# Will this change to a Trainium2 kernel pass its check?

The kernel runs 3 model parts in a row (beit, dsv2, gptneo) on the 8 cores of one Trainium2 chip. It is written with Tile and Bass and kept as a source tree under src/, which a build step joins into one file. The check builds it, runs it in the instruction-level simulator with the race detector on, and compares the outputs with a reference. The source before the change passes.

## The change

~~~diff
--- a/src/beit/stages.py
+++ b/src/beit/stages.py
@@ -60,12 +60,12 @@
         scatter(cc, 0, t.mixr[:], t.mixT[:], "R p (S c) -> S p R c")
         own_rows(k)
         vectors(k)
-        dsv2.tables(k)
-        dsv2.diagonals(k)
+        dsv2.fold_query(k)
         done = {}
         with tc.tile_critical(name="beit_out", done=done):
             nc.sync.wait_ge(s.pe, 1)
-            k.load(done, "beit.wdn", "dsv2.lift")
+            k.load(done, "beit.wdn", "dsv2.wg2")
+            warm(nc, arena, c, 6, 8)
             at = out_proj.project(nc, arena, c, t, s)
             warm(nc, arena, c, 6, 8)
             at = out_proj.norm(nc, arena, c, t, s, at)
@@ -75,14 +75,14 @@
                                  c.cols_a, c.eps6, *[arena.banks[i] for i in (0, 2, 3, 4, 5, 6, 7)]])
         for p, (dst, src) in enumerate(zip(mlp.landing(t), (t.hs0, t.hs1, t.hs2, t.hs3))):
             gather(cc, (1, 2, 13, 14)[p], flat(dst), src[:].rearrange("p k c -> p (k c)"), hold=p == 3)
+        dsv2.tables(k)
         dsv2.fold_own(k)
-        dsv2.fold_query(k)
         gather(cc, 12, k.d.wkv[:], k.d.wkvs[:])
         done = {}
         with tc.tile_critical(name="beit_mlp", done=done):
             nc.sync.wait_ge(s.pe, 1)
             k.load(done, "dsv2.wg0", "dsv2.wg0")
-            warm(nc, arena, c, 6, 3)
+            warm(nc, arena, c, 6, 6)
             at = mlp.up(nc, arena, c, t, s)
             done[(s.pe, at[0])] = [t.wup[:], *[x[:] for x in mlp.landing(t)]]
             at = mlp.down(nc, arena, t, s, at)
--- a/src/common/order.py
+++ b/src/common/order.py
@@ -2,10 +2,10 @@
     "beit.x0", "beit.x1", "beit.x2", "beit.x3", "beit.wq", "beit.wk", "beit.wv", "beit.hank0", "beit.hank1",
     "dsv2.wqr", "beit.wo", "beit.wup",
     "beit.bor", "beit.lsr", "dsv2.cos", "dsv2.sin", "dsv2.grow",
-    "beit.wdn", "dsv2.lift",
+    "beit.wdn", "dsv2.lift", "dsv2.wg2",
     "dsv2.wg0",
-    "gptneo.k0", "gptneo.k1", "dsv2.wo", "dsv2.wu0",
-    "dsv2.wg2", "dsv2.wu2", "dsv2.wg1", "dsv2.wu1", "dsv2.sg1", "dsv2.su1", "dsv2.wd0", "dsv2.wd1", "dsv2.wd2", "dsv2.wd3",
+    "gptneo.k0", "gptneo.k1", "dsv2.wo", "dsv2.wu0", "dsv2.wu2",
+    "dsv2.wg1", "dsv2.wu1", "dsv2.sg1", "dsv2.su1", "dsv2.wd0", "dsv2.wd1", "dsv2.wd2", "dsv2.wd3",
     "gptneo.wq", "gptneo.wk", "gptneo.wv", "gptneo.v0", "gptneo.v1", "gptneo.wo",
 )
 NUMBER = {name: n for n, name in enumerate(ORDER)}
--- a/src/dsv2/plan.py
+++ b/src/dsv2/plan.py
@@ -10,8 +10,8 @@
     "dsv2.wg": ("gate", 0, [128, 16, 880], BF16),
     "dsv2.wu": ("up", 0, [128, 16, 880], BF16),
     "dsv2.wd": ("down", 0, [128, 7, 2048], BF16),
-    "dsv2.diag": ("act", 2048, [128, 16, 128], BF16),
-    "dsv2.down": ("act", 6144, [128, 2, 128], BF16),
+    "dsv2.half": ("act", 2048, [128, 3, 384], F32),
+    "dsv2.halfo": ("act", 2048, [128, 576], F32),
     "dsv2.gown": ("const", 9984, [128, 2], F32),
     "dsv2.qtab": ("const", 3200, [128, 384], F32),
     "dsv2.cs": ("const", 4736, [128, 3, 128], BF16),
--- a/src/dsv2/stages.py
+++ b/src/dsv2/stages.py
@@ -15,7 +15,8 @@
         done = {}
         with tc.tile_critical(name="dsv2_entry", done=done):
             nc.sync.wait_ge(s.pe, 3)
-            k.load(done, "gptneo.k0", "dsv2.wu0")
+            k.load(done, "gptneo.k0", "dsv2.wu2")
+            warm(nc, arena, c, 4, 8)
             at = latents.norm(nc, arena, c, t, s)
             query.piece(nc, arena, t, 0)
             query.piece(nc, arena, t, 1)
@@ -26,7 +27,7 @@
             done[(s.dve, at[2])] = [arena.banks[3][:]]
             at = query.last_piece(nc, arena, t, s, at)
             settle(done, s, at, [t.wqc, t.latn, t.ktmp, t.krot, t.kcs, t.small, t.hT, t.rall, t.rq, t.qn, t.qr, t.qtab,
-                                 c.eye, c.ones32, c.cols_b, c.eps6, *[arena.banks[i] for i in (1, 2, 4, 7)]])
+                                 c.eye, c.ones, c.ones32, c.cols_b, c.eps6, *[arena.banks[i] for i in (1, 2, 4, 7)]])
         gather(cc, 2, beit.flat(t.lat), t.lsrc[:].rearrange("p k c -> p (k c)"))
         beit.rows(k)
         done = {}
@@ -61,7 +62,7 @@
     done = {}
     with tc.tile_critical(name="dsv2_up", done=done):
         nc.sync.wait_ge(s.pe, 1)
-        k.load(done, "dsv2.wg2", "gptneo.wo")
+        k.load(done, "dsv2.wg1", "gptneo.wo")
         warm(nc, arena, c, 7, 8)
         at = hidden.up(nc, arena, c, t, s)
         settle(done, s, at, [t.xg0, t.xg1, t.wg, t.wu, t.ssall, t.rst, t.rstg, t.gates, t.t1, t.t2, t.sil, t.hid, c.ones, c.eye, c.ones32,
--- a/src/dsv2/start.py
+++ b/src/dsv2/start.py
@@ -3,23 +3,19 @@
 def fold_own(k):
     s, t, done = k.s, k.d, {}
     with k.tc.tile_critical(name="dsv2_fold", done=done):
-        at = weights.fold_own(k.nc, k.arena, k.c, t, s, k.on_dve, (0, 0, 0, 0))
-        settle(done, s, at, [t.gown, t.down, t.wkvo, t.wkvs, k.c.eye, k.c.cols_b, k.arena.banks[3], k.arena.banks[7]])
-def diagonals(k):
-    s, t, done = k.s, k.d, {}
-    with k.tc.tile_critical(name="dsv2_diag", done=done):
-        at = weights.diagonals(k.nc, k.c, t, s)
-        settle(done, s, at, [t.diag, k.c.eye, k.c.cols_b])
+        at = weights.fold_own(k.nc, k.c, t, s, k.on_dve)
+        settle(done, s, at, [t.gown, t.halfo, t.wkvo, t.wkvs, k.c.cols_b])
 def fold_query(k):
     s, t, done = k.s, k.d, {}
     with k.tc.tile_critical(name="dsv2_fold_q", done=done):
-        at = weights.fold_query(k.nc, k.arena, k.c, t, s)
-        settle(done, s, at, [t.diag, t.wqr, t.wqc, *[k.arena.banks[i] for i in (0, 1, 2, 6)]])
+        at = weights.fold_query(k.nc, k.c, t, s)
+        settle(done, s, at, [t.half, t.wqr, t.wqc, k.c.cols_b])
 def tables(k):
     s, t, done = k.s, k.d, {}
     with k.tc.tile_critical(name="dsv2_tables", done=done):
         at = weights.tables(k.nc, k.arena, k.c, t, s, config.SCALE, k.on_dve)
-        settle(done, s, at, [t.cs, t.cst, t.kcs, t.tab, t.town, t.grow, t.gates, t.qtab, k.c.eye, k.c.ones, k.arena.banks[1], k.arena.banks[7]])
+        settle(done, s, at, [t.cs, t.cst, t.kcs, t.tab, t.town, t.grow, t.gates, t.qtab, k.c.eye, k.c.ones,
+                             *[k.arena.banks[i] for i in (1, 6, 7)]])
 def landing(k):
     return [k.d.hT[:, p, :, :, :] for p in range(4)]
 
--- a/src/dsv2/weights.py
+++ b/src/dsv2/weights.py
@@ -2,58 +2,49 @@
 from concourse import mybir
 from src.common.consts import first_column
 from src.common.order import NUMBER
-from src.common.pe import accumulate, empty, turn
+from src.common.pe import turn
+from src.common.warm import warm
 from src.common.sems import RING
 ALU = mybir.AluOpType
 ACT = mybir.ActivationFunctionType
-def diagonals(nc, c, t, s):
+def fold_query(nc, c, t, s):
     g = first_column("dsv2_g_a")
-    for j in range(16):
-        d = nc.scalar.activation(t.diag[:, j, :], c.eye[:], ACT.Copy, scale=c.cols_b[:, g + j:g + j + 1])
-    d.then_inc(s.act, 1)
-    return 0, 1, 0, 0
-def fold_query(nc, arena, c, t, s):
     load = NUMBER["dsv2.wqr"]
-    nc.tensor.wait_ge(s.ring[load % RING], 16 * (load // RING + 1))
+    for engine in (nc.scalar, nc.vector):
+        engine.wait_ge(s.ring[load % RING], 16 * (load // RING + 1))
     for k in range(8):
-        out = arena.bank((0, 2, 1, 6)[k % 4], 384)
-        if k >= 4:
-            nc.tensor.wait_ge((s.act, s.dve)[k % 2], k // 2 - 1)
-        nc.tensor.matmul(out, t.diag[:, k, :], t.wqr[:, k, :], start=True, stop=False)
-        nc.tensor.matmul(out, t.diag[:, 8 + k, :], t.wqr[:, 8 + k, :], start=False, stop=True).then_inc(s.pe, 1)
-        (nc.scalar, nc.vector)[k % 2].wait_ge(s.pe, k + 1)
-        empty(nc, s, k % 2 == 0, t.wqc[:, k, :].rearrange("p (h c) -> p h c", h=2)[:, :, 0:192], out.rearrange("p (h c) -> p h c", h=2))
+        half = t.half[:, k % 3, :]
+        if k >= 3:
+            nc.scalar.wait_ge(s.dve, k - 2)
+        nc.scalar.activation(half, t.wqr[:, k, :], ACT.Copy, scale=c.cols_b[:, g + k:g + k + 1]).then_inc(s.act, 1)
+        nc.vector.wait_ge(s.act, k + 1)
+        nc.vector.scalar_tensor_tensor(t.wqc[:, k, :].rearrange("p (h c) -> p h c", h=2)[:, :, 0:192],
+                                       t.wqr[:, 8 + k, :].rearrange("p (h c) -> p h c", h=2), c.cols_b[:, g + 8 + k:g + 9 + k],
+                                       half.rearrange("p (h c) -> p h c", h=2), ALU.mult, ALU.add).then_inc(s.dve, 1)
     w = t.wqc[:, :, :].rearrange("p k (h c) -> p k h c", h=2)
-    nc.vector.wait_ge(s.act, 4)
-    nc.vector.wait_ge(s.dve, 4)
+    nc.vector.wait_ge(s.dve, 8)
     nc.vector.tensor_copy(w[:, :, :, 192:224], w[:, :, :, 160:192])
     nc.vector.tensor_copy(w[:, :, :, 224:256], w[:, :, :, 128:160]).then_inc(s.dve, 1)
-    return 8, 4, 5, 0
-def fold_own(nc, arena, c, t, s, pid, at):
-    pe, act, dve, pool = at
+    return 0, 8, 9, 0
+def fold_own(nc, c, t, s, pid):
     g = first_column("dsv2_g_a")
     gains = c.cols_b[:, g:g + 16].rearrange("p (n k) -> p n k", n=2)
     nc.vector.tensor_copy(t.gown[:].unsqueeze(2), gains[:, :, bass.ds(pid, 1)]).then_inc(s.dve, 1)
-    nc.vector.wait_ge(s.dve, dve + 1)
-    for n in range(2):
-        last = nc.vector.tensor_scalar(t.down[:, n, :], c.eye[:], t.gown[:, n:n + 1], None, ALU.mult)
-    last.then_inc(s.dve, 1)
-    nc.tensor.wait_ge(s.own, 32)
-    nc.tensor.wait_ge(s.dve, dve + 2)
-    for bank, cols in ((7, slice(0, 512)), (3, slice(512, 576))):
-        out = arena.bank(bank, cols.stop - cols.start)
-        accumulate(nc, out, ((t.down[:, n, :], t.wkvo[:, n, cols]) for n in range(2))).then_inc(s.pe, 1)
-    nc.scalar.wait_ge(s.pe, pe + 1)
-    empty(nc, s, True, t.wkvs[:, 0:512], arena.bank(7))
-    nc.vector.wait_ge(s.pe, pe + 2)
-    empty(nc, s, False, t.wkvs[:, 512:576], arena.bank(3, 64))
-    return pe + 2, act + 1, dve + 3, pool
+    for engine in (nc.scalar, nc.vector):
+        engine.wait_ge(s.own, 32)
+    nc.scalar.wait_ge(s.dve, 1)
+    nc.scalar.activation(t.halfo[:], t.wkvo[:, 0, :], ACT.Copy, scale=t.gown[:, 0:1]).then_inc(s.act, 1)
+    nc.vector.wait_ge(s.dve, 1)
+    nc.vector.wait_ge(s.act, 1)
+    nc.vector.scalar_tensor_tensor(t.wkvs[:], t.wkvo[:, 1, :], t.gown[:, 1:2], t.halfo[:], ALU.mult, ALU.add).then_inc(s.dve, 1)
+    return 0, 1, 2, 0
 def tables(nc, arena, c, t, s, scale, pid):
     for name, engine in (("grow", nc.tensor), ("cos", nc.vector), ("sin", nc.vector)):
         load = NUMBER["dsv2." + name]
         engine.wait_ge(s.ring[load % RING], 16 * (load // RING + 1))
     gates = arena.bank(1, 384)
     nc.tensor.matmul(gates, c.ones[0:1, :], t.grow[:], start=True, stop=True).then_inc(s.pe, 1)
+    warm(nc, arena, c, 6, 3)
     cos, sin = (t.cst[:, n, :].rearrange("p (i c) -> p i c", i=3) for n in range(2))
     nc.vector.tensor_copy(t.cs[:, :, 0:64].rearrange("p i (d c) -> p i d c", d=2), cos.unsqueeze(2).broadcast_to([128, 3, 2, 32]))
     nc.vector.tensor_copy(t.cs[:, :, 96:128], sin)
@@ -62,6 +53,7 @@
     out = arena.bank16(7)
     nc.tensor.wait_ge(s.dve, 1)
     turn(nc, out, (t.cs[:, i, :] for i in range(3)), c.eye).then_inc(s.pe, 1)
+    warm(nc, arena, c, 6, 8)
     nc.vector.wait_ge(s.pe, 1)
     nc.vector.tensor_copy(t.gates[:, 0, :], gates)
     nc.vector.tensor_copy(t.gates[0:64, 1, :], gates[0:64, :])
~~~

## Review

The change replaces matmul folds by engine arithmetic, moves dsv2.wg2 earlier in the load order and moves tables later. What does src/beit/stages.py hold around these calls, in full order?

~~~text
$ cat -n src/beit/stages.py | sed -n '1,80p'
1	from src.beit import attention as mix
2	from src.beit import finish, loads, mlp, norm_in, out_proj, qkv
3	from src.common import consts, stream
4	from src.common.exchange import EVERY, gather, scatter
5	from src.common.sems import settle
6	from src.common.warm import warm
7	from src.dsv2 import loads as dsv2_loads
8	from src.dsv2 import start as dsv2
9	def flat(x):
10	    return x[:].rearrange("p r k c -> p r (k c)")
11	def start(k):
12	    nc, c, s, t, d = k.nc, k.c, k.s, k.b, k.d
13	    nc.scalar.preload_act_table_set("natural_log_exp_and_others")
14	    done = {}
15	    with k.tc.tile_critical(name="loads_in", done=done):
16	        k.load(done, "beit.x0", "beit.hank1")
17	        k.on_sp = nc.sync.partition_id()
18	    with k.tc.tile_critical(name="pid_dve", done={(s.dve, 1): []}):
19	        k.on_dve = nc.vector.partition_id()
20	        nc.vector.nop().then_inc(s.dve, 1)
21	    consts.build(nc, c)
22	    done = {}
23	    with k.tc.tile_critical(name="own", done=done):
24	        out_proj.choose(nc, c, t, s, k.on_dve)
25	        done[(s.dve, 2)] = [t.sel[:], c.eye[:]]
26	        k.pid = nc.gpsimd.partition_id()
27	        nc.gpsimd.nop().then_inc(s.pool, 1)
28	        done[(s.pool, 1)] = []
29	def vectors(k):
30	    arena, c, s, t, done = k.arena, k.c, k.s, k.b, {}
31	    with k.tc.tile_critical(name="beit_vec", done=done):
32	        at = out_proj.vectors(k.nc, arena, c, t, s)
33	        settle(done, s, at, [t.lsa, t.lsr, t.bls, c.cols_a, c.ones, arena.banks[3]])
34	def own_rows(k):
35	    t, done = k.b, {}
36	    with k.tc.tile_critical(name="beit_own", done=done):
37	        out_proj.own_rows(k.nc, k.arena, t).then_inc(k.s.pe, 1)
38	        done[(k.s.pe, 1)] = [t.sel[:], t.x[:], k.arena.banks[5][:]]
39	def attention(k):
40	    nc, tc, arena, c, s, t = k.nc, k.tc, k.arena, k.c, k.s, k.b
41	    done = {}
42	    with tc.tile_critical(name="beit_in", done=done):
43	        nc.sync.wait_ge(s.pe, 1)
44	        sp = k.load(done, "dsv2.wqr", "dsv2.wqr")
45	        sp = stream.own(nc, s, done, dsv2_loads.own_tiles(k.d, k.ins, k.on_sp), k.d.wkvo, sp)
46	        k.load(done, "beit.wo", "dsv2.grow", sp)
47	        warm(nc, arena, c, 5, 12)
48	        consts.load_first(nc, c, s, k.ins)
49	        consts.load_columns(nc, c, s, k.ins)
50	        at = norm_in.run(nc, arena, c, t, s)
51	        done.update({(s.dve, at[2] + 1): [c.cols_a[:]], (s.dve, at[2] + 3): [c.cols_b[:]]})
52	        at = qkv.run(nc, arena, c, t, s, at)
53	        at = mix.run(nc, arena, c, t, s, at)
54	        settle(done, s, at, [t.x, t.h, t.hT, t.stats, t.aggr, t.small, t.wq, t.wk, t.wv, t.qT, t.kT, t.v, t.p, t.pt, t.mixT, t.hank,
55	                             t.gb, c.eye, c.flip, c.ones, c.first, c.rows_a, c.rows_b, c.eps6, *arena.banks])
56	def feed_forward(k):
57	    nc, tc, arena, c, s, t = k.nc, k.tc, k.arena, k.c, k.s, k.b
58	    land = [t.mixr, *mlp.landing(t), t.yall0, t.yall1, t.yall2, t.yall3, k.d.hT, k.d.rall, k.d.wkv]
59	    with tc.collective(replica_groups=EVERY, shared_outs=[x[:] for x in land], sems=15) as cc:
60	        scatter(cc, 0, t.mixr[:], t.mixT[:], "R p (S c) -> S p R c")
61	        own_rows(k)
62	        vectors(k)
63	        dsv2.tables(k)
64	        dsv2.diagonals(k)
65	        done = {}
66	        with tc.tile_critical(name="beit_out", done=done):
67	            nc.sync.wait_ge(s.pe, 1)
68	            k.load(done, "beit.wdn", "dsv2.lift")
69	            at = out_proj.project(nc, arena, c, t, s)
70	            warm(nc, arena, c, 6, 8)
71	            at = out_proj.norm(nc, arena, c, t, s, at)
72	            done.update({(s.act, at[1] - 1): [t.hs0[:]], (s.dve, at[2] - 1): [t.hs1[:]], (s.act, at[1]): [t.hs2[:]], (s.dve, at[2]): [t.hs3[:]]})
73	            at = out_proj.turn_residual(nc, arena, c, t, s, at)
74	            settle(done, s, at, [t.mixr, t.wo, t.lsa, t.bor, t.x1, t.stats, t.aggr, t.small, t.hn, t.x1bT, t.bls, c.eye, c.eye32, c.halves, c.ones,
75	                                 c.cols_a, c.eps6, *[arena.banks[i] for i in (0, 2, 3, 4, 5, 6, 7)]])
76	        for p, (dst, src) in enumerate(zip(mlp.landing(t), (t.hs0, t.hs1, t.hs2, t.hs3))):
77	            gather(cc, (1, 2, 13, 14)[p], flat(dst), src[:].rearrange("p k c -> p (k c)"), hold=p == 3)
78	        dsv2.fold_own(k)
79	        dsv2.fold_query(k)
80	        gather(cc, 12, k.d.wkv[:], k.d.wkvs[:])
~~~

Lines 63-80 show tables and diagonals before beit_out, and both folds after the four gathers. Which files of src/ exist, so that the load stream, the arena and the semaphores can be followed?

~~~text
$ wc -l src/*
    1 src/NAME
   33 src/beit/attention.py
    3 src/beit/config.py
   53 src/beit/finish.py
   17 src/beit/loads.py
   46 src/beit/mlp.py
   47 src/beit/norm_in.py
   88 src/beit/out_proj.py
   59 src/beit/plan.py
   46 src/beit/qkv.py
  115 src/beit/stages.py
  206 src/build.py
   36 src/common/arena.py
   65 src/common/consts.py
   13 src/common/counts.py
   12 src/common/exchange.py
    6 src/common/norms.py
   11 src/common/order.py
   16 src/common/pe.py
   12 src/common/sems.py
   82 src/common/softmax.py
   18 src/common/stream.py
    3 src/common/warm.py
   34 src/dsv2/attention.py
    4 src/dsv2/config.py
   39 src/dsv2/down.py
   56 src/dsv2/experts.py
   23 src/dsv2/finish.py
   45 src/dsv2/latents.py
   25 src/dsv2/lift.py
   25 src/dsv2/loads.py
   50 src/dsv2/out_proj.py
   76 src/dsv2/plan.py
   29 src/dsv2/query.py
  111 src/dsv2/stages.py
   24 src/dsv2/start.py
   78 src/dsv2/weights.py
   41 src/gptneo/attention.py
    1 src/gptneo/config.py
   10 src/gptneo/loads.py
   28 src/gptneo/norm.py
   28 src/gptneo/out_proj.py
   30 src/gptneo/plan.py
   31 src/gptneo/qkv.py
   70 src/gptneo/stages.py
   15 src/gptneo/weights.py
    6 src/main.py
   48 src/schedule.py
   12 src/shards.py
 1927 total
~~~

The file list gives 49 entries. Hazards to settle are memory overlap, ring counts and critical order. How does src/common/stream.py issue a load?

~~~text
$ cat -n src/common/stream.py | sed -n '1,18p'
1	from src.common.order import NUMBER, ORDER
2	from src.common.sems import RING
3	def issue(nc, s, loads, done, first, last, at=0):
4	    numbers = range(NUMBER[first], NUMBER[last] + 1)
5	    for i, n in enumerate(numbers):
6	        dst, src, tensor = loads[ORDER[n]]
7	        if n >= RING:
8	            nc.sync.wait_ge(s.ring[n % RING], 16 * (n // RING))
9	        nc.sync.dma_start(dst, src).then_inc(s.ring[n % RING], 16)
10	        nc.sync.nop().then_inc(s.sp, 1)
11	        done[(s.sp, at + i + 1)] = [tensor[:]]
12	    return at + len(numbers)
13	def own(nc, s, done, pairs, tensor, at):
14	    for dst, src in pairs:
15	        nc.sync.dma_start(dst, src).then_inc(s.own, 16)
16	    nc.sync.nop().then_inc(s.sp, 1)
17	    done[(s.sp, at + 1)] = [tensor[:]]
18	    return at + 1
~~~

stream.py waits for the ring predecessor. Where does src/dsv2/plan.py place wg and the tiles of the act region?

~~~text
$ cat -n src/dsv2/plan.py | sed -n '1,76p'
1	from src.common.arena import BF16, F32
2	TABLE = {
3	    "dsv2.wqr": ("raw", 0, [128, 16, 384], BF16),
4	    "dsv2.wkv": ("raw", 12288, [128, 8, 576], BF16),
5	    "dsv2.wkvo": ("raw", 21504, [128, 2, 576], BF16),
6	    "dsv2.wkvs": ("raw", 23808, [128, 576], BF16),
7	    "dsv2.wqc": ("attn", 0, [128, 8, 512], BF16),
8	    "dsv2.lift": ("attn", 17408, [128, 4, 512], BF16),
9	    "dsv2.wo": ("attn", 21504, [128, 16, 256], BF16),
10	    "dsv2.wg": ("gate", 0, [128, 16, 880], BF16),
11	    "dsv2.wu": ("up", 0, [128, 16, 880], BF16),
12	    "dsv2.wd": ("down", 0, [128, 7, 2048], BF16),
13	    "dsv2.diag": ("act", 2048, [128, 16, 128], BF16),
14	    "dsv2.down": ("act", 6144, [128, 2, 128], BF16),
15	    "dsv2.gown": ("const", 9984, [128, 2], F32),
16	    "dsv2.qtab": ("const", 3200, [128, 384], F32),
17	    "dsv2.cs": ("const", 4736, [128, 3, 128], BF16),
18	    "dsv2.kcs": ("const", 5504, [64, 128], BF16),
19	    "dsv2.cst": ("const", 7296, [128, 2, 96], BF16),
20	    "dsv2.tab": ("const", 7680, [128, 384], BF16),
21	    "dsv2.town": ("const", 8448, [128, 64], BF16),
22	    "dsv2.grow": ("const", 8960, [1, 384], BF16),
23	    "dsv2.gates": ("const", 5760, [128, 2, 384], BF16),
24	    "dsv2.lsrc": ("const", 7296, [128, 5, 64], BF16),
25	    "dsv2.latn": ("const", 7936, [64, 512], BF16),
26	    "dsv2.krot": ("const", 8960, [64, 2, 64], BF16),
27	    "dsv2.ktmp": ("const", 9216, [64, 2, 64], F32),
28	    "dsv2.small": ("const", 9728, [128, 64], F32),
29	    "dsv2.hT": ("attn", 8192, [128, 4, 8, 2, 64], BF16),
30	    "dsv2.rall": ("act", 0, [1, 8, 64], F32),
31	    "dsv2.rq": ("act", 2048, [128, 384], F32),
32	    "dsv2.lat": ("early", 8192, [128, 8, 5, 64], BF16),
33	    "dsv2.mix0": ("early", 13312, [128, 8, 384], BF16),
34	    "dsv2.mix1": ("early", 19456, [128, 8, 384], BF16),
35	    "dsv2.resid": ("early", 25600, [128, 6, 2, 64], BF16),
36	    "dsv2.qn": ("early", 27648, [128, 2, 384], BF16),
37	    "dsv2.qr": ("early", 29184, [128, 2, 384], BF16),
38	    "dsv2.kn": ("early", 30720, [128, 2, 384], BF16),
39	    "dsv2.v": ("early", 32256, [128, 3, 256], BF16),
40	    "dsv2.pt": ("early", 33792, [128, 2, 3, 384], BF16),
41	    "dsv2.p": ("early", 38400, [128, 3, 384], BF16),
42	    "dsv2.latv": ("act", 2048, [128, 4, 384], BF16),
43	    "dsv2.mixs0": ("act", 5120, [128, 384], BF16),
44	    "dsv2.mixs1": ("act", 5888, [128, 384], BF16),
45	    "dsv2.x2T": ("raw", 24576, [128, 2, 384], F32),
46	    "dsv2.residg": ("act", 6656, [128, 2, 384], BF16),
47	    "dsv2.xgs0": ("early", 35328, [128, 192], BF16),
48	    "dsv2.xgs1": ("early", 35712, [128, 192], BF16),
49	    "dsv2.xgs2": ("early", 36096, [128, 384], BF16),
50	    "dsv2.sq": ("early", 36864, [128, 2, 384], BF16),
51	    "dsv2.ssrow": ("early", 38400, [1, 384], F32),
52	    "dsv2.x2n": ("act", 5376, [128, 3, 256], F32),
53	    "dsv2.xg0": ("early", 0, [128, 8, 384], BF16),
54	    "dsv2.xg1": ("early", 6144, [128, 8, 384], BF16),
55	    "dsv2.ssall": ("early", 40960, [8, 384], F32),
56	    "dsv2.rst": ("early", 27648, [128, 384], F32),
57	    "dsv2.rstg": ("early", 29184, [128, 2, 384], F32),
58	    "dsv2.t1": ("early", 32256, [128, 2, 384], F32),
59	    "dsv2.t2": ("early", 35328, [128, 2, 384], F32),
60	    "dsv2.sil": ("early", 38400, [128, 2, 384], BF16),
61	    "dsv2.hid": ("act", 0, [128, 7, 384], BF16),
62	    "dsv2.ysrc0": ("early", 13312, [128, 2048], BF16),
63	    "dsv2.ysrc1": ("early", 17408, [128, 2048], BF16),
64	    "dsv2.ysrc2": ("early", 21504, [128, 2048], BF16),
65	    "dsv2.yall0": ("gate", 0, [128, 8, 256], BF16),
66	    "dsv2.yall1": ("gate", 4096, [128, 8, 256], BF16),
67	    "dsv2.y16all": ("gate", 12288, [128, 8, 256], BF16),
68	    "dsv2.y1all0": ("up", 0, [128, 8, 256], BF16),
69	    "dsv2.y1all1": ("up", 4096, [128, 8, 256], BF16),
70	    "dsv2.y1all2": ("up", 8192, [128, 8, 256], BF16),
71	    "dsv2.four": ("up", 12288, [128, 4, 256], F32),
72	    "dsv2.y16s": ("gate", 22016, [128, 16, 16], BF16),
73	    "dsv2.y1n0": ("gate", 25088, [128, 256], BF16),
74	    "dsv2.y1n1": ("gate", 25600, [128, 256], BF16),
75	    "dsv2.y1n2": ("gate", 26112, [128, 256], BF16),
76	}
~~~

The dsv2 plan gives the act region in which the change puts half and halfo. Which tiles of src/beit/plan.py lie in the act and gate regions at those bytes?

~~~text
$ cat -n src/beit/plan.py | sed -n '1,59p'
1	from src.common.arena import BF16, F32
2	TABLE = {
3	    "beit.wq": ("early", 0, [128, 8, 128], BF16),
4	    "beit.wk": ("early", 2048, [128, 8, 128], BF16),
5	    "beit.wv": ("early", 4096, [128, 8, 128], BF16),
6	    "beit.wo": ("early", 6144, [128, 8, 1024], BF16),
7	    "beit.wup": ("early", 22528, [128, 8, 512], BF16),
8	    "beit.wdn": ("early", 30720, [128, 4, 1024], BF16),
9	    "beit.hank": ("early", 38912, [128, 2, 896], BF16),
10	    "beit.x": ("down", 0, [128, 4, 1024], BF16),
11	    "beit.h": ("down", 8192, [128, 4, 1024], BF16),
12	    "beit.hT": ("down", 16384, [128, 8, 512], BF16),
13	    "beit.qT": ("down", 24576, [128, 512], BF16),
14	    "beit.kT": ("down", 25600, [128, 512], BF16),
15	    "beit.v": ("down", 26624, [128, 4, 128], BF16),
16	    "beit.mixT": ("down", 27648, [128, 512], BF16),
17	    "beit.pt": ("down", 8192, [128, 2, 4, 512], BF16),
18	    "beit.p": ("act", 2048, [128, 3, 512], BF16),
19	    "beit.x1": ("down", 16384, [128, 512], F32),
20	    "beit.hn": ("down", 18432, [128, 512], BF16),
21	    "beit.lsa": ("up", 1024, [128, 512], BF16),
22	    "beit.bor": ("up", 2048, [1, 1024], BF16),
23	    "beit.lsr": ("up", 4096, [1, 1024], BF16),
24	    "beit.hs0": ("act", 8192, [128, 2, 64], BF16),
25	    "beit.hs1": ("act", 8448, [128, 2, 64], BF16),
26	    "beit.hs2": ("act", 8704, [128, 2, 64], BF16),
27	    "beit.hs3": ("act", 8960, [128, 2, 64], BF16),
28	    "beit.x1bT": ("act", 9216, [128, 8, 64], F32),
29	    "beit.hall0": ("up", 10240, [128, 8, 2, 64], BF16),
30	    "beit.hall1": ("up", 12288, [128, 8, 2, 64], BF16),
31	    "beit.hall2": ("up", 14336, [128, 8, 2, 64], BF16),
32	    "beit.hall3": ("up", 16384, [128, 8, 2, 64], BF16),
33	    "beit.yall0": ("up", 18432, [128, 8, 2, 64], BF16),
34	    "beit.yall1": ("up", 20480, [128, 8, 2, 64], BF16),
35	    "beit.yall2": ("up", 22528, [128, 8, 2, 64], BF16),
36	    "beit.yall3": ("up", 24576, [128, 8, 2, 64], BF16),
37	    "beit.mixr": ("up", 26624, [128, 8, 64], BF16),
38	    "beit.ysrc0": ("down", 8192, [128, 8, 2, 64], BF16),
39	    "beit.ysrc1": ("down", 10240, [128, 8, 2, 64], BF16),
40	    "beit.ysrc2": ("down", 12288, [128, 8, 2, 64], BF16),
41	    "beit.ysrc3": ("down", 14336, [128, 8, 2, 64], BF16),
42	    "beit.hid": ("down", 24576, [128, 4, 512], BF16),
43	    "beit.y0p0": ("act", 8192, [128, 2, 64], BF16),
44	    "beit.y0p1": ("act", 8448, [128, 2, 64], BF16),
45	    "beit.y0p2": ("act", 8704, [128, 2, 64], BF16),
46	    "beit.y0p3": ("act", 8960, [128, 2, 64], BF16),
47	    "beit.yrow0": ("act", 8448, [128, 1024], BF16),
48	    "beit.yrow1": ("act", 10496, [128, 1024], BF16),
49	    "beit.yrow2": ("raw", 27648, [128, 1024], BF16),
50	    "beit.yrow3": ("const", 7296, [128, 1024], BF16),
51	    "beit.sq": ("act", 6656, [128, 8, 64], BF16),
52	    "beit.rinv": ("act", 7680, [128, 64], F32),
53	    "beit.sel": ("act", 7168, [128, 4, 64], BF16),
54	    "beit.stats": ("act", 13312, [128, 4, 2, 6], F32),
55	    "beit.aggr": ("act", 13504, [128, 4, 2], F32),
56	    "beit.small": ("act", 13568, [128, 64], F32),
57	    "beit.gb": ("act", 13856, [128, 2, 8], F32),
58	    "beit.bls": ("act", 13824, [128, 8], F32),
59	}
~~~

The act tile half ends at 2048 plus 3*384*4, which is 6656, where beit.sq starts, under sel at 7168; beit.p, rq and halfo share its bytes. The order of loads changes, so a wait that uses NUMBER follows the new number of its load. What ring size and settle rule does src/common/sems.py define?

~~~text
$ cat -n src/common/sems.py | sed -n '1,12p'
1	RING = 24
2	class Sems:
3	    def __init__(self, tc):
4	        self.pe, self.act, self.dve, self.pool, self.sp = (tc.alloc_semaphore(n) for n in ("pe", "act", "dve", "pool", "sp"))
5	        self.own = tc.alloc_semaphore("own")
6	        self.first = tc.alloc_semaphore("first")
7	        self.cols_a, self.cols_b = tc.alloc_semaphore("cols_a"), tc.alloc_semaphore("cols_b")
8	        self.ring = [tc.alloc_semaphore(f"ring{i}") for i in range(RING)]
9	def settle(done, s, at, tensors):
10	    for sem, value in zip((s.pe, s.act, s.dve, s.pool), at):
11	        if value:
12	            done.setdefault((sem, value), []).extend(x[:] for x in tensors)
~~~

RING is 24. In src/dsv2/weights.py, which PE counts follow the trailing warm of tables?

~~~text
$ cat -n src/dsv2/weights.py | sed -n '1,78p'
1	import concourse.bass as bass
2	from concourse import mybir
3	from src.common.consts import first_column
4	from src.common.order import NUMBER
5	from src.common.pe import accumulate, empty, turn
6	from src.common.sems import RING
7	ALU = mybir.AluOpType
8	ACT = mybir.ActivationFunctionType
9	def diagonals(nc, c, t, s):
10	    g = first_column("dsv2_g_a")
11	    for j in range(16):
12	        d = nc.scalar.activation(t.diag[:, j, :], c.eye[:], ACT.Copy, scale=c.cols_b[:, g + j:g + j + 1])
13	    d.then_inc(s.act, 1)
14	    return 0, 1, 0, 0
15	def fold_query(nc, arena, c, t, s):
16	    load = NUMBER["dsv2.wqr"]
17	    nc.tensor.wait_ge(s.ring[load % RING], 16 * (load // RING + 1))
18	    for k in range(8):
19	        out = arena.bank((0, 2, 1, 6)[k % 4], 384)
20	        if k >= 4:
21	            nc.tensor.wait_ge((s.act, s.dve)[k % 2], k // 2 - 1)
22	        nc.tensor.matmul(out, t.diag[:, k, :], t.wqr[:, k, :], start=True, stop=False)
23	        nc.tensor.matmul(out, t.diag[:, 8 + k, :], t.wqr[:, 8 + k, :], start=False, stop=True).then_inc(s.pe, 1)
24	        (nc.scalar, nc.vector)[k % 2].wait_ge(s.pe, k + 1)
25	        empty(nc, s, k % 2 == 0, t.wqc[:, k, :].rearrange("p (h c) -> p h c", h=2)[:, :, 0:192], out.rearrange("p (h c) -> p h c", h=2))
26	    w = t.wqc[:, :, :].rearrange("p k (h c) -> p k h c", h=2)
27	    nc.vector.wait_ge(s.act, 4)
28	    nc.vector.wait_ge(s.dve, 4)
29	    nc.vector.tensor_copy(w[:, :, :, 192:224], w[:, :, :, 160:192])
30	    nc.vector.tensor_copy(w[:, :, :, 224:256], w[:, :, :, 128:160]).then_inc(s.dve, 1)
31	    return 8, 4, 5, 0
32	def fold_own(nc, arena, c, t, s, pid, at):
33	    pe, act, dve, pool = at
34	    g = first_column("dsv2_g_a")
35	    gains = c.cols_b[:, g:g + 16].rearrange("p (n k) -> p n k", n=2)
36	    nc.vector.tensor_copy(t.gown[:].unsqueeze(2), gains[:, :, bass.ds(pid, 1)]).then_inc(s.dve, 1)
37	    nc.vector.wait_ge(s.dve, dve + 1)
38	    for n in range(2):
39	        last = nc.vector.tensor_scalar(t.down[:, n, :], c.eye[:], t.gown[:, n:n + 1], None, ALU.mult)
40	    last.then_inc(s.dve, 1)
41	    nc.tensor.wait_ge(s.own, 32)
42	    nc.tensor.wait_ge(s.dve, dve + 2)
43	    for bank, cols in ((7, slice(0, 512)), (3, slice(512, 576))):
44	        out = arena.bank(bank, cols.stop - cols.start)
45	        accumulate(nc, out, ((t.down[:, n, :], t.wkvo[:, n, cols]) for n in range(2))).then_inc(s.pe, 1)
46	    nc.scalar.wait_ge(s.pe, pe + 1)
47	    empty(nc, s, True, t.wkvs[:, 0:512], arena.bank(7))
48	    nc.vector.wait_ge(s.pe, pe + 2)
49	    empty(nc, s, False, t.wkvs[:, 512:576], arena.bank(3, 64))
50	    return pe + 2, act + 1, dve + 3, pool
51	def tables(nc, arena, c, t, s, scale, pid):
52	    for name, engine in (("grow", nc.tensor), ("cos", nc.vector), ("sin", nc.vector)):
53	        load = NUMBER["dsv2." + name]
54	        engine.wait_ge(s.ring[load % RING], 16 * (load // RING + 1))
55	    gates = arena.bank(1, 384)
56	    nc.tensor.matmul(gates, c.ones[0:1, :], t.grow[:], start=True, stop=True).then_inc(s.pe, 1)
57	    cos, sin = (t.cst[:, n, :].rearrange("p (i c) -> p i c", i=3) for n in range(2))
58	    nc.vector.tensor_copy(t.cs[:, :, 0:64].rearrange("p i (d c) -> p i d c", d=2), cos.unsqueeze(2).broadcast_to([128, 3, 2, 32]))
59	    nc.vector.tensor_copy(t.cs[:, :, 96:128], sin)
60	    nc.vector.tensor_scalar(t.cs[:, :, 64:96], sin, -1.0, None, ALU.mult).then_inc(s.dve, 1)
61	    nc.vector.memset(t.gates[64:128, 1, :], 1.0)
62	    out = arena.bank16(7)
63	    nc.tensor.wait_ge(s.dve, 1)
64	    turn(nc, out, (t.cs[:, i, :] for i in range(3)), c.eye).then_inc(s.pe, 1)
65	    nc.vector.wait_ge(s.pe, 1)
66	    nc.vector.tensor_copy(t.gates[:, 0, :], gates)
67	    nc.vector.tensor_copy(t.gates[0:64, 1, :], gates[0:64, :])
68	    nc.vector.wait_ge(s.pe, 2)
69	    nc.vector.tensor_copy(t.tab[:].rearrange("c (p i) -> c i p", i=3), out[:, 0:384].rearrange("c (i p) -> c i p", i=3)).then_inc(s.dve, 1)
70	    nc.vector.wait_ge(s.dve, 2)
71	    nc.vector.tensor_copy(t.town[:], t.tab[:, bass.ds((pid * 64 + 256) % 384, 64)]).then_inc(s.dve, 1)
72	    nc.tensor.wait_ge(s.dve, 3)
73	    own = arena.bank16(7)[0:64, 384:512]
74	    nc.tensor.transpose(own, t.town[:], c.eye[:]).then_inc(s.pe, 1)
75	    nc.vector.tensor_scalar(t.qtab[:], t.tab[:], scale, None, ALU.mult)
76	    nc.vector.wait_ge(s.pe, 3)
77	    nc.vector.tensor_copy(t.kcs[:], own).then_inc(s.dve, 1)
78	    return 3, 0, 4, 0
~~~

The trailing PE transpose with its third increment follows both warms in tables. What does src/common/warm.py write, read and increment?

~~~text
$ cat -n src/common/warm.py | sed -n '1,3p'
1	def warm(nc, arena, c, bank, n):
2	    for _ in range(n):
3	        nc.tensor.matmul(arena.bank(bank), c.ones[:], c.eye[:].unsqueeze(1).broadcast_to([128, 4, 128]), start=True, stop=True)
~~~

warm increments nothing. In src/dsv2/stages.py, what do dsv2_entry, dsv2_up and the criticals between them use and declare?

~~~text
$ cat -n src/dsv2/stages.py | sed -n '1,75p'
1	from contextlib import contextmanager
2	from src.beit import stages as beit
3	from src.beit.finish import row_tiles as beit_rows
4	from src.common.counts import Counts, finish
5	from src.common.exchange import EVERY, credit, gather, hold, scatter
6	from src.common.sems import settle
7	from src.common.warm import warm
8	from src.dsv2 import attention as mix
9	from src.dsv2.config import HALVES
10	from src.dsv2 import down as out_sums, experts as hidden, finish as total, latents, lift, out_proj, query
11	from src.gptneo import stages as gptneo
12	def attention(k):
13	    nc, tc, arena, c, s, t = k.nc, k.tc, k.arena, k.c, k.s, k.d
14	    with tc.collective(replica_groups=EVERY, shared_outs=[x[:] for x in (t.lat, t.mix0, t.mix1)], sems=3) as cc:
15	        done = {}
16	        with tc.tile_critical(name="dsv2_entry", done=done):
17	            nc.sync.wait_ge(s.pe, 3)
18	            k.load(done, "gptneo.k0", "dsv2.wu0")
19	            at = latents.norm(nc, arena, c, t, s)
20	            query.piece(nc, arena, t, 0)
21	            query.piece(nc, arena, t, 1)
22	            at = latents.turn(nc, arena, c, t, s, at)
23	            done[(s.dve, at[2])] = [t.lsrc[:], arena.banks[0][:], arena.banks[5][:]]
24	            query.piece(nc, arena, t, 2)
25	            at = query.roots(nc, arena, c, t, s, at)
26	            done[(s.dve, at[2])] = [arena.banks[3][:]]
27	            at = query.last_piece(nc, arena, t, s, at)
28	            settle(done, s, at, [t.wqc, t.latn, t.ktmp, t.krot, t.kcs, t.small, t.hT, t.rall, t.rq, t.qn, t.qr, t.qtab,
29	                                 c.eye, c.ones32, c.cols_b, c.eps6, *[arena.banks[i] for i in (1, 2, 4, 7)]])
30	        gather(cc, 2, beit.flat(t.lat), t.lsrc[:].rearrange("p k c -> p (k c)"))
31	        beit.rows(k)
32	        done = {}
33	        with tc.tile_critical(name="dsv2_mix", done=done):
34	            at = lift.run(nc, arena, c, t, s, k.on_dve)
35	            at, first = mix.run(nc, arena, c, t, s, at)
36	            done[(s.act, first)] = [t.mixs0[:]]
37	            settle(done, s, at, [t.lat, t.latv, t.lift, t.kn, t.v, t.qn, t.qr, t.p, t.pt, t.small, t.mixs1, t.hT, t.resid, t.residg,
38	                                 c.eye, c.mask, c.cols_b, *arena.banks])
39	        for h, (dst, src) in enumerate(((t.mix0, t.mixs0), (t.mix1, t.mixs1))):
40	            gather(cc, h, dst[:], src[:])
41	        for h in range(2):
42	            gptneo.keys(k, h)
43	def experts(k):
44	    nc, tc, arena, c, s, t = k.nc, k.tc, k.arena, k.c, k.s, k.d
45	    with tc.collective(replica_groups=EVERY, shared_outs=[x[:] for x in (t.xg0, t.xg1, t.ssall)], sems=4) as cc:
46	        done = {}
47	        with tc.tile_critical(name="dsv2_out", done=done):
48	            warm(nc, arena, c, 3, 3)
49	            at = out_proj.run(nc, arena, c, t, s)
50	            done.update({(s.dve, 1): [t.xgs0[:]], (s.dve, 2): [t.xgs1[:]], (s.dve, 5): [t.xgs2[:]], (s.dve, 7): [t.x2T[:]]})
51	            settle(done, s, at, [t.wo, t.mix0, t.mix1, t.resid, t.residg, t.sq, t.ssrow, c.ones, c.eye, c.cols_b,
52	                                 *[arena.banks[i] for i in (0, 1, 2, 3, 4)]])
53	        for i, tokens in enumerate(HALVES):
54	            gather(cc, i, t.xg0[:, :, tokens], (t.xgs0, t.xgs1)[i][:])
55	        gather(cc, 2, t.xg1[:], t.xgs2[:])
56	        gather(cc, 3, t.ssall[:], t.ssrow[:], "R p c -> S (R p) c")
57	    done = {}
58	    with tc.tile_critical(name="dsv2_x2rows", done=done):
59	        at = total.residual_rows(nc, arena, c, t, s)
60	        settle(done, s, at, [t.x2T, t.x2n, c.eye32, arena.banks[5], arena.banks[6]])
61	    done = {}
62	    with tc.tile_critical(name="dsv2_up", done=done):
63	        nc.sync.wait_ge(s.pe, 1)
64	        k.load(done, "dsv2.wg2", "gptneo.wo")
65	        warm(nc, arena, c, 7, 8)
66	        at = hidden.up(nc, arena, c, t, s)
67	        settle(done, s, at, [t.xg0, t.xg1, t.wg, t.wu, t.ssall, t.rst, t.rstg, t.gates, t.t1, t.t2, t.sil, t.hid, c.ones, c.eye, c.ones32,
68	                             c.eps6, *[arena.banks[i] for i in (0, 1, 2, 3, 4, 7)]])
69	@contextmanager
70	def sums(k):
71	    t, g = k.d, k.g
72	    land = [t.yall0, t.yall1, t.y16all, t.y1all0, t.y1all1, t.y1all2, g.oall]
73	    with k.tc.collective(replica_groups=EVERY, shared_outs=[x[:] for x in land], sems=9) as cc:
74	        yield cc
75	def last_tokens(k, cc):
~~~

wg2 and wu2 now arrive in earlier criticals. Which ring waits in src/dsv2/experts.py cover them, and does one rely on load order?

~~~text
$ cat -n src/dsv2/experts.py | sed -n '1,56p'
1	from concourse import mybir
2	from src.common.norms import inv_root
3	from src.common.order import NUMBER
4	from src.common.sems import RING
5	from src.dsv2.config import HALVES, HID_TILES
6	ALU = mybir.AluOpType
7	ACT = mybir.ActivationFunctionType
8	def half(nc, arena, t, s, w, name, bank, j, m, tokens=slice(0, 384)):
9	    n = HID_TILES[j]
10	    for part in {0: (f"w{name}0",), 2: (f"w{name}2",), 3: (f"w{name}1",), 5: (f"s{name}1",)}.get(j, ()) if m == 0 else ():
11	        load = NUMBER["dsv2." + part]
12	        nc.tensor.wait_ge(s.ring[load % RING], 16 * (load // RING + 1))
13	    for r in range(8):
14	        mm = nc.tensor.matmul(arena.bank(bank, 384, rows=n)[:, tokens], w[:, 2 * r + m, j * 128:j * 128 + n], (t.xg0, t.xg1)[m][:, r, tokens],
15	                              start=m == 0 and r == 0 and tokens.start == 0, stop=m == 1 and r == 7)
16	    return mm
17	def inverse_root(nc, arena, c, t, s):
18	    ss = arena.bank(4, 384)
19	    nc.tensor.matmul(ss, c.ones32[0:8, :], t.ssall[:], start=True, stop=True).then_inc(s.pe, 1)
20	    nc.scalar.wait_ge(s.pe, 3)
21	    inv_root(nc, s, 0, t.rst[:], ss, c.eps6[:], 1.0 / 2048)
22	    nc.vector.wait_ge(s.act, 2)
23	    for i in range(2):
24	        nc.vector.tensor_tensor(t.rstg[:, i, :], t.rst[:], t.gates[:, i, :], ALU.mult).then_inc(s.dve, 1)
25	def up(nc, arena, c, t, s):
26	    for tokens in HALVES:
27	        for j in range(2):
28	            half(nc, arena, t, s, t.wg, "g", j, j, 0, tokens)
29	            half(nc, arena, t, s, t.wu, "u", 2 + j, j, 0, tokens)
30	    for j, n in enumerate(HID_TILES):
31	        b = j % 2
32	        if j >= 2:
33	            nc.tensor.wait_ge(s.dve, 3 * (j - 2) + 3)
34	            half(nc, arena, t, s, t.wg, "g", b, j, 0)
35	        half(nc, arena, t, s, t.wg, "g", b, j, 1).then_inc(s.pe, 1)
36	        if j >= 2:
37	            nc.tensor.wait_ge(s.dve, 3 * (j - 2) + 4)
38	            half(nc, arena, t, s, t.wu, "u", 2 + b, j, 0)
39	        half(nc, arena, t, s, t.wu, "u", 2 + b, j, 1).then_inc(s.pe, 1)
40	        if j == 0:
41	            inverse_root(nc, arena, c, t, s)
42	        of_gate, of_up = (1, 2) if j == 0 else (2 * j + 2, 2 * j + 3)
43	        t1, t2, sil = t.t1[0:n, b, :], t.t2[0:n, b, :], t.sil[0:n, b, :]
44	        scale = t.rst[0:n, :] if j == 6 else t.rstg[0:n, 1 if j == 5 else 0, :]
45	        nc.vector.wait_ge(s.pe, of_gate)
46	        if j == 0:
47	            nc.vector.wait_ge(s.dve, 2)
48	        nc.vector.tensor_tensor(t1, arena.bank(b, 384, rows=n), t.rst[0:n, :], ALU.mult).then_inc(s.dve, 1)
49	        nc.scalar.wait_ge(s.dve, 3 * j + 3)
50	        nc.scalar.activation(sil, t1, ACT.Silu).then_inc(s.act, 1)
51	        nc.vector.wait_ge(s.pe, of_up)
52	        nc.vector.tensor_tensor(t2, arena.bank(2 + b, 384, rows=n), scale, ALU.mult).then_inc(s.dve, 1)
53	        nc.vector.wait_ge(s.act, j + 3)
54	        nc.vector.wait_ge(s.dve, 3 * j + 4)
55	        nc.vector.tensor_tensor(t.hid[0:n, j, :], t2, sil, ALU.mult).then_inc(s.dve, 1)
56	    return 15, 9, 23, 0
~~~

Expert ring waits name each load. tables now stands behind the held gather. What does hold do in src/common/exchange.py?

~~~text
$ cat -n src/common/exchange.py | sed -n '1,12p'
1	CORES = 8
2	EVERY = [list(range(CORES))]
3	def gather(cc, n, dst, src, pattern="R p c -> S p R c", hold=False):
4	    inc = cc.remote_dma_broadcast_einops(dst, src, remote_sem=cc.sems[n], repeat=pattern)
5	    cc.wait_inc(cc.sems[n], inc, acquire=[dst], block_collective=hold)
6	def scatter(cc, n, dst, src, pattern="R p S c -> S p R c"):
7	    inc = cc.remote_dma_broadcast_einops(dst, src, remote_sem=cc.sems[n], rearrange=pattern)
8	    cc.wait_inc(cc.sems[n], inc, acquire=[dst])
9	def credit(cc, n, buffer):
10	    return cc.remote_sem_update_broadcast(cc.sems[n], release=[buffer]).ins.remote_sem_inc()
11	def hold(cc, n, credits):
12	    cc.wait_inc(cc.sems[n], credits, block_collective=True)
~~~

hold is passed to wait_inc as block_collective. Which banks does src/dsv2/query.py use inside dsv2_entry, and can the new warm matmuls on bank 4 meet a reader there?

~~~text
$ cat -n src/dsv2/query.py | sed -n '1,29p'
1	from concourse import mybir
2	from src.dsv2 import config
3	ALU = mybir.AluOpType
4	BANKS = (4, 1, 2, 7)
5	def piece(nc, arena, t, p, outputs=range(4)):
6	    h = t.hT[:, p, :, :, :]
7	    for n in outputs:
8	        for k in range(2):
9	            mm = nc.tensor.matmul(arena.bank(BANKS[n], 384), t.wqc[:, 2 * p + k, n * 128:(n + 1) * 128], h[:, 2:8, k, :],
10	                                  start=p == 0 and k == 0, stop=p == 3 and k == 1)
11	    return mm
12	def roots(nc, arena, c, t, s, at):
13	    pe, act, dve, pool = at
14	    row = arena.bank(3, 384)
15	    nc.tensor.wait_ge(s.dve, dve)
16	    nc.tensor.matmul(row, c.ones32[0:1, :], t.rall[0:1, 2:8, :], start=True, stop=True).then_inc(s.pe, 1)
17	    nc.vector.wait_ge(s.pe, pe + 1)
18	    nc.vector.tensor_scalar(t.rq[:], row, config.SCALE, None, ALU.mult)
19	    nc.vector.tensor_tensor(t.qtab[:], row, t.qtab[:], ALU.mult).then_inc(s.dve, 1)
20	    return pe + 1, act, dve + 1, pool
21	def last_piece(nc, arena, t, s, at):
22	    pe, act, dve, pool = at
23	    nc.vector.wait_ge(s.dve, dve)
24	    for n in range(4):
25	        piece(nc, arena, t, 3, (n,)).then_inc(s.pe, 1)
26	        nc.vector.wait_ge(s.pe, pe + n + 1)
27	        dst, table = ((t.qr, t.qtab) if n % 2 else (t.qn, t.rq))
28	        nc.vector.tensor_tensor(dst[:, n // 2, :], arena.bank(BANKS[n], 384), table[:], ALU.mult).then_inc(s.dve, 1)
29	    return pe + 4, act, dve + 4, pool
~~~

src/dsv2/query.py starts bank 4 with start=True at p 0 and line 26 waits before its read, so the earlier warm is overwritten in the 384 columns that query.py reads. Does the changed kernel pass the check?

## Verdict

1. The change folds by ACT and DVE through half and halfo, runs fold_query before beit_out and tables after the gathers, loads wg2 and wu2 earlier, and adds warm matmuls.
2. Memory: half spans act 2048 to 6656, ending where sq begins; halfo ends at 4352. beit.p and rq share bytes but are settled aliases. wg2 writes gate bytes, where the two plans place beside wg only later tiles.
3. fold_query: PE, ACT and DVE counts ordered it before. Now ACT waits dve k-2 before reusing half[k%3], DVE waits act k+1, and the copies wait dve 8; settle gives 8 and 9, as incremented. fold_own gives 1 and 2. Both engines wait for the wqr ring, or own at 32.
4. Ring: wu0 becomes load 24, wu2 stays load 25, and they wait for slots 0 and 1; the k.load ranges are contiguous. experts.py line 12 awaits each part by NUMBER.
5. Warm: bank 6 in tables is listed, and the third PE increment follows both warms. Bank 4 in dsv2_entry is listed, c.ones is added, and query.py restarts the bank.
6. Deadlock: the held gather sets block_collective; tables and the folds issue no collective operations.
7. The heaviest risk is reuse of half; step 3 closes it. A cycle introduced by the scheduler was not traced and is weighed as unlikely.

Forecast: passes.

## The check

~~~text
tile_stack_beit_dsv2_gptneo.py: 47 modules, 1758 lines
Relative error of output 0 in the simulator: 3.510e-03
Relative error of output 1 in the simulator: 5.937e-03
Relative error of output 2 in the simulator: 6.653e-03
1 passed
~~~

## What the pass rests on

The check passed with relative errors 3.510e-03, 5.937e-03 and 6.653e-03, which answers the question but does not show why. The reuse of the three slots of half rests on one ACT wait in fold_query. Does the check catch its removal?

In fold_query, wait_ge(s.dve, k - 2) on the scalar engine keeps the ACT write of slot k % 3 of half behind the DVE scalar_tensor_tensor of step k - 3, which reads that slot. The remaining DVE wait on s.act orders each read after its own write, but nothing orders the write of step k after the read of step k - 3. Without the wait the ACT engine may overwrite the slot while DVE still has to read it, and the race detector should report a data race on half.

~~~diff
--- a/src/dsv2/weights.py
+++ b/src/dsv2/weights.py
@@ -14,8 +14,6 @@
         engine.wait_ge(s.ring[load % RING], 16 * (load // RING + 1))
     for k in range(8):
         half = t.half[:, k % 3, :]
-        if k >= 3:
-            nc.scalar.wait_ge(s.dve, k - 2)
         nc.scalar.activation(half, t.wqr[:, k, :], ACT.Copy, scale=c.cols_b[:, g + k:g + k + 1]).then_inc(s.act, 1)
         nc.vector.wait_ge(s.act, k + 1)
         nc.vector.scalar_tensor_tensor(t.wqc[:, k, :].rearrange("p (h c) -> p h c", h=2)[:, :, 0:192],
~~~

The build should succeed. The simulator run should stop with a RaceCondition on dsv2.half between the ACT activation and the DVE scalar_tensor_tensor in fold_query of src/dsv2/weights.py, likely at step 3 against step 0.

~~~text
tile_stack_beit_dsv2_gptneo.py: 47 modules, 1756 lines
E   concourse.bass_interp.WorkerRaceCondition: Worker process crashed during simulation: 1 (exit code 1), 2 (exit code 1), 3 (exit code 1), 4 (exit code 1), 5 (exit code 1), 6 (exit code 1), 7 (exit code 1), 8 (exit code 1)
E   Worker 1 raised bass_rust.RaceCondition: Single-core race (core 0)
E   WRITE(timed_kernel/dsv2.half_174) without proper synchronization with prior op READ(timed_kernel/dsv2.half_174) which is DVE instruction #56, but this WRITE is only synchronized with DVE instructions through #54.
E   Prior Instruction I-780 : DVE TensorScalarPtr wait:S[Pool_88]>=7 out=[dt.bfloat16@timed_kernel/dsv2.wqc_168_set:[[4096, 128], [256, 2], [1, 192]]] in=[dt.bfloat16@timed_kernel/dsv2.wqr_164_set+3072:[[6144, 128], [1, 384]], dt.float32@timed_kernel/const.cols_b_104_set+8:[[64, 128], [1, 1]], dt.float32@timed_kernel/dsv2.half_174_set:[[1152, 128], [1, 384]]] op0=AluOpType.mult reverse0=False op1=AluOpType.add reverse1=False apply_transpose=False is_tensor_scalar_addr=False is_scalar_tensor_tensor=True is_tensor_tensor_scan=False negate_second_output=False  update:S[dve]++1 layer=timed_kernel
E   Current Instruction I-787 : ACT Activation out=[dt.float32@timed_kernel/dsv2.half_174_set:[[1152, 128], [1, 384]]] in=[dt.bfloat16@timed_kernel/dsv2.wqr_164_set+1152:[[6144, 128], [1, 384]], 0, dt.float32@timed_kernel/const.cols_b_104_set+3:[[64, 128], [1, 1]], 0] func=ActivationFunctionType.Copy  update:S[act]++1 layer=timed_kernel
E   Prior READ AP: PhysicalAccessPattern(ap=[[1152, 128], [1, 384]], offset=0, dtype=dt.float32, dynamic_ap_info=None, memref='timed_kernel/dsv2.half_174', memsetref='timed_kernel/dsv2.half_174_set', shape_register=None, bass_ap=None)
E   Current WRITE AP: PhysicalAccessPattern(ap=[[1152, 128], [1, 384]], offset=0, dtype=dt.float32, dynamic_ap_info=None, memref='timed_kernel/dsv2.half_174', memsetref='timed_kernel/dsv2.half_174_set', shape_register=None, bass_ap=None)
E   Shadow view of prior READ:378
E   Shadow view of current WRITE:378
E   Prior Instruction Traceback:
E     File "test_sim_stack_beit_dsv2_gptneo.py", line 1161, in test_tile_stack_beit_dsv2_gptneo
E       _rtest()
E     File "test_sim_stack_beit_dsv2_gptneo.py", line 867, in test_tile_stack_beit_dsv2_gptneo
E       _ret = tile_stack_beit_dsv2_gptneo_kernel(tc, ins, outs)
E     File "src/main.py:6, in tile_stack_beit_dsv2_gptneo_kernel
E       schedule__run(tc, ins, outs)
E     File "src/schedule.py:31, in schedule__run
E       beit_stages__feed_forward(k)
E     File "src/beit/stages.py:63, in beit_stages__feed_forward
E       dsv2_start__fold_query(k)
E     File "src/dsv2/start.py:11, in dsv2_start__fold_query
E       at = dsv2_weights__fold_query(k.nc, k.c, t, s)
E     File "src/dsv2/weights.py:19, in dsv2_weights__fold_query
E       nc.vector.scalar_tensor_tensor(t.wqc[:, k, :].rearrange("p (h c) -> p h c", h=2)[:, :, 0:192],
E   Current Instruction Traceback:
E     File "test_sim_stack_beit_dsv2_gptneo.py", line 1161, in test_tile_stack_beit_dsv2_gptneo
E       _rtest()
E     File "test_sim_stack_beit_dsv2_gptneo.py", line 867, in test_tile_stack_beit_dsv2_gptneo
E       _ret = tile_stack_beit_dsv2_gptneo_kernel(tc, ins, outs)
E     File "src/main.py:6, in tile_stack_beit_dsv2_gptneo_kernel
E       schedule__run(tc, ins, outs)
E     File "src/schedule.py:31, in schedule__run
E       beit_stages__feed_forward(k)
E     File "src/beit/stages.py:63, in beit_stages__feed_forward
E       dsv2_start__fold_query(k)
E     File "src/dsv2/start.py:11, in dsv2_start__fold_query
E       at = dsv2_weights__fold_query(k.nc, k.c, t, s)
E     File "src/dsv2/weights.py:17, in dsv2_weights__fold_query
E       nc.scalar.activation(half, t.wqr[:, k, :], dsv2_weights__ACT.Copy, scale=c.cols_b[:, g + k:g + k + 1]).then_inc(s.act, 1)
E   caused by RuntimeError: in instruction I-787: OpDebugInfo(OpDebugInfoData { op_name: None, tensorizer_id: None, filename: Some("tile_stack_beit_dsv2_gptneo.py"), lineno: Some(709), bass_funcname: Some("dsv2_weights__fold_query"), kernel_name: Some("test_tile_stack_beit_dsv2_gptneo:timed_kernel"), 
E   (The other workers' errors are in this exception's `raised`, and on stderr.)
1 failed
~~~

## Why

In fold_query of src/dsv2/weights.py, eight steps share the three slots of dsv2.half. ACT writes slot k % 3, DVE reads it, and from k = 3 on ACT first waits for s.dve to reach k - 2, the count of the read at step k - 3. The changed kernel passed. Without that wait, the race detector reported a RaceCondition: the ACT write of step 3 was not ordered behind the DVE read of step 0. The runs do not isolate the load order, the moved sections, the warm matmuls or fold_own. In fold_query, each reuse of a buffer, four PSUM banks before the change and three slots after it, had its writer wait for the earlier reader's count, and removing the wait for the slots failed.

Read before the verdict: src/beit/stages.py:1-80, src/common/stream.py:1-18, src/dsv2/plan.py:1-76, src/beit/plan.py:1-59, src/common/sems.py:1-12, src/dsv2/weights.py:1-78, src/common/warm.py:1-3, src/dsv2/stages.py:1-75, src/dsv2/experts.py:1-56, src/common/exchange.py:1-12, src/dsv2/query.py:1-29.
